# Will this change to a Trainium2 kernel pass its check?

The kernel runs 3 model parts in a row (loftr, citri, dsdec) on the 8 cores of one Trainium2 chip. It is written with Tile and Bass and kept as a source tree under src/, which a build step joins into one file. The check builds it, runs it in the instruction-level simulator with the race detector on, and compares the outputs with a reference. The source before the change passes.

## The change

~~~diff
--- a/src/citri/down.py
+++ b/src/citri/down.py
@@ -10,8 +10,9 @@
     k.nc.gpsimd.memset(a.pat[:, 0:6], 1.0).then_inc(k.pool, 1)
     k.nc.gpsimd.memset(a.pat[:, 6:7], 128.0).then_inc(k.pool, 1)
     k.nc.gpsimd.memset(a.pat[:, 7:14], 0.0).then_inc(k.pool, 1)
-    k.nc.sync.dma_start(out=a.brow[0:1, 0:2, :].rearrange("o i c -> o (i c)"), in_=k.ins["citri_b_down0"].rearrange("(o c) -> o c", o=1)).then_inc(k.small.bdown, 16)
     return n._replace(pool=n.pool + 3)
+def bias(k):
+    k.nc.sync.dma_start(out=k.a.brow[0:1, 0:2, :].rearrange("o i c -> o (i c)"), in_=k.ins["citri_b_down0"].rearrange("(o c) -> o c", o=1)).then_inc(k.small.bdown, 16)
 def rows(k, n, act):
     nc, a = k.nc, k.a
     out = [a.f32(BANK)[:, o * W:o * W + W] for o in range(8)]
--- a/src/citri/norm.py
+++ b/src/citri/norm.py
@@ -1,7 +1,7 @@
 from src.citri import conv
 from src.citri.config import ORDER, VEC
 from src.common import consts, norms
-def run(k, n, pe):
+def run(k, n, pe, wait, filled):
     nc, a = k.nc, k.a
     for i, (engine, copy, sem) in enumerate(((nc.scalar, nc.scalar.copy, k.act), (nc.vector, nc.vector.tensor_copy, k.dve), (nc.scalar, nc.scalar.copy, k.act))):
         engine.wait_ge(k.pe, pe - 2 + i)
@@ -12,10 +12,12 @@
     nc.tensor.wait_ge(k.act, n.act)
     nc.tensor.wait_ge(k.dve, n.dve)
     n = norms.mean(k, n, a.ones10[:], 2, 128, [a.ub[:, b, :] for b in range(8)], a.mu2[:])
-    consts.warm(k, 6, 24)
+    n = wait(n)
+    consts.warm(k, 6, 6)
     spans = (slice(0, 3), slice(3, 6), slice(6, 8))
     n = norms.center(k, n, [(src, a.c2[:, b, c], a.mu2[:, c], m) for i in range(3) for src, b, c, m in conv.parts(a, i)],
                      [(a.c2[:, s, :], a.c2q[:, s, :], 2 * i + 2) for i, s in enumerate(spans)])
+    n = filled(n)
     n = norms.deviation(k, n, a.ones10[:], 3, 128, [(a.c2q[:, b, :], n.act - 2 + b // 3) for b in range(8)], a.eps[:, 1:2], a.rs3[:])
     consts.warm(k, 6, 18)
     return norms.scale(k, n, a.c2, a.rs3[:], a.h3, 128, a.vc2, [VEC["g_a"] + b for b in ORDER])
--- a/src/citri/plan.py
+++ b/src/citri/plan.py
@@ -3,6 +3,6 @@
     "ones10 vc2 diag wup wdown wsq wex vr3 vc3 csb cs turn ub mu2 c2 c2q rs3 gb2 hid2 pat wq3 rot lat2 lat3 lat4 lat5 latT2 qs qpad whose "
 )
 PAIR = (
-    "ident brow pat y0o gb2 h3p psend vc2 wdown wsq ysb wuk wukT wkv lat3 lat4 lat5 latT3 latT4 latT5 "
+    "ident brow pat y0o gb2 h3p psend vc2 wdown wsq ysb wuk wukT wkv lat5 latT5 "
 )
 
--- a/src/common/arena.py
+++ b/src/common/arena.py
@@ -36,7 +36,7 @@
     ("x3f", [128, 8, 48], F32), ("x3", [128, 8, 48], BF), ("x3q", [128, 8, 48], BF), ("xg", [128, 16, 48], BF), ("r3", [128, 48], F32), ("r3c", [48, 1], F32),
     ("qn", [128, 2, 48], BF), ("qr", [64, 2, 48], BF), ("qs", [128, 8, 10, 6], BF), ("qall", [128, 8, 10, 6], BF), ("qpad", [128, 5, 6, 32], BF),
     ("kvs", [48, 72], BF), ("kvall", [6, 8, 72], BF), ("latn", [6, 576], BF), ("lsq", [6, 4], F32), ("krt", [64, 6], BF),
-    ("newT", [128, 5, 6], BF), ("P", [96, 2, 512], BF), ("smx", [96, 2, 8], F32), ("dg", [96, 2, 96], BF), ("PT", [128, 2, 4, 96], BF), ("pn", [96, 2, 6], BF), ("PTn", [6, 2, 96], BF), ("ctxT", [128, 4, 96], BF),
+    ("newT", [128, 5, 6], BF), ("P", [96, 2, 512], BF), ("smx", [96, 2, 8], F32), ("sown", [96, 2, 3], F32), ("snew", [96, 2], F32), ("dg", [96, 2, 96], BF), ("PT", [128, 2, 4, 96], BF), ("pn", [96, 2, 6], BF), ("PTn", [6, 2, 96], BF), ("ctxT", [128, 4, 96], BF),
     ("y2T", [128, 16, 48], BF), *((f"y2r{q}", [48, 512], BF) for q in range(4)), ("rotT", [64, 6, 512], BF),
 ]
 PSEND = [("psend", [128, 8, 128], BF)]
--- a/src/common/exchange.py
+++ b/src/common/exchange.py
@@ -6,7 +6,8 @@
             before()
         incs = [cc.remote_dma_broadcast_einops(dst, src, remote_sem=recv, **pattern) for (dst, src, pattern), recv in zip(moves, cc.sems)]
         for (dst, _, _), recv, inc in zip(moves, cc.sems, incs):
-            cc.wait_inc(recv, inc, acquire=[dst])
+            for _ in range(8):
+                cc.wait_inc(recv, inc // 8, acquire=[dst], block_collective=True)
         return cc.last_trigger
 GATHER = dict(repeat="R p f -> S p R f")
 def to_partner(k, ready, dst, src, there, credit=None):
--- a/src/common/softmax.py
+++ b/src/common/softmax.py
@@ -11,9 +11,8 @@
     nc.scalar.wait_ge(k.dve, dve)
     nc.scalar.activation(out=out, in_=src, func=AF.Exp, scale=scale, bias=stats[:, 1:2], accum_out=stats[:, 2:3]).then_inc(k.act, 1)
     return n._replace(act=n.act + 1)
-def late(k, n, src, stats, scale, pe, dve):
+def late(k, n, src, stats, scale, dve):
     nc = k.nc
-    nc.vector.wait_ge(k.pe, pe)
     nc.vector.wait_ge(k.dve, dve)
     nc.vector.tensor_scalar(stats[:, 3:4], src, stats[:, 0:1], -scale, OP.max, OP.mult).then_inc(k.dve, 1)
     nc.scalar.wait_ge(k.dve, n.dve + 1)
--- a/src/dsdec/cache.py
+++ b/src/dsdec/cache.py
@@ -17,13 +17,15 @@
             cols = [slice(128 * (2 * h + c), 128 * (2 * h + c) + 128) for c in range(2)]
             transposes.turn(k, pair[h], ((k.a.lat[first + i][:, j, cols[c]], c * 512 + j * 128) for c in range(2) for j in range(4))).then_inc(k.pe, 1)
     return n._replace(pe=n.pe + 2 * len(banks))
-def copied(k, n, first, banks, pe):
+def copied(k, n, first, banks, pe, alone=False):
     nc = k.nc
+    act, dve = (nc.scalar, nc.scalar.copy, k.act), (nc.vector, nc.vector.tensor_copy, k.dve)
     for i, (*pair, _, _) in enumerate(banks):
-        for h, (engine, copy, sem) in enumerate(((nc.scalar, nc.scalar.copy, k.act), (nc.vector, nc.vector.tensor_copy, k.dve))):
+        for h, (engine, copy, sem) in enumerate((dve if alone else act, dve)):
             engine.wait_ge(k.pe, pe + 2 * i + h + 1)
             copy(k.a.latT[first + i][:, 2 * h:2 * h + 2, :].rearrange("p c s -> p (c s)"), k.a.bf(pair[h])).then_inc(sem, 1)
-    return n._replace(act=n.act + len(banks), dve=n.dve + len(banks))
+    m = len(banks)
+    return n._replace(act=n.act + (0 if alone else m), dve=n.dve + (2 * m if alone else m))
 def latents(k, n, first, banks):
     banks = [(x, y, n.act + left, n.dve + left) for x, y, left in banks]
     return copied(k, turned(k, n, first, banks), first, banks, n.pe)
--- a/src/dsdec/latent.py
+++ b/src/dsdec/latent.py
@@ -18,9 +18,9 @@
     nc.vector.tensor_copy(a.krt[:], a.bf(0)[0:64, 24:30]).then_inc(k.dve, 1)
     nc.vector.tensor_copy(a.newT[:, 0:4, :], a.bf(0)[:, 0:24].rearrange("p (c b) -> p c b", c=4)).then_inc(k.dve, 1)
     return n._replace(pe=n.pe + 1, act=n.act + 3, dve=n.dve + 3)
-def rotary(k, n):
+def rotary(k, n, part):
     nc, a = k.nc, k.a
-    nc.tensor.wait_ge(k.dve, n.dve - 1)
+    nc.tensor.wait_ge(k.dve, part)
     nc.tensor.matmul(a.f32(1)[0:64, 0:6], a.turn[:], a.krt[:], start=True, stop=True).then_inc(k.pe, 1)
     nc.vector.wait_ge(k.pe, n.pe + 1)
     nc.vector.tensor_copy(a.newT[0:64, 4, :], a.f32(1)[0:64, 0:6]).then_inc(k.dve, 1)
--- a/src/dsdec/plan.py
+++ b/src/dsdec/plan.py
@@ -3,7 +3,7 @@
     "ident eps e2r sq sqb vc2 gl wex x3f x3 x3q xg vc3 r3 r3c ones10 wq3 wkv qn qr turn wukT rot rotT wuv0 wuv1 wuv2 wuv3 wgate wdown hid2 precv yT y0o y1T "
 )
 ATTEND = (
-    "ones5 ident eps qall qpad kvall latn lsq gc krt turn latT0 latT1 latT2 latT3 latT4 latT5 rotT newT P smx dg PT whose pn PTn lat0 lat1 lat2 lat3 lat4 lat5 ctxT wuv0 wuv1 wuv2 "
+    "ones5 ident eps qall qpad kvall latn lsq gc krt turn latT0 latT1 latT2 latT3 latT4 latT5 rotT newT P smx sown snew dg PT whose pn PTn lat0 lat1 lat2 lat3 lat4 lat5 ctxT wuv0 wuv1 wuv2 "
     "wuv3 wo3 wupg fall "
 )
 PROJECT = (
--- a/src/dsdec/scores.py
+++ b/src/dsdec/scores.py
@@ -1,3 +1,5 @@
+from src.common.gemm import product
+from src.common.ops import AX, OP
 BANKS, NEW = (4, 6), 5
 def pack(k, n):
     for h, (copy, sem) in enumerate(((k.nc.vector.tensor_copy, k.dve), (k.nc.scalar.copy, k.act))):
@@ -7,7 +9,7 @@
 def span(k, t):
     return k.a.f32(BANKS[t])[0:96, :]
 def new_span(k, t):
-    return k.a.f32(NEW)[0:96, t:t + 1]
+    return k.a.snew[:, t:t + 1]
 def past(k, n, t, parts):
     nc, a = k.nc, k.a
     for c in parts:
@@ -19,15 +21,18 @@
         ins.then_inc(k.pe, 1)
         n = n._replace(pe=n.pe + 1)
     return n
-def new(k, n):
+def new(k, n, keys):
     nc, a = k.nc, k.a
-    nc.tensor.wait_ge(k.dve, n.dve)
+    nc.tensor.wait_ge(k.dve, keys)
     for t in range(2):
-        for i in range(3):
-            b = 3 * t + i
-            for c in range(5):
-                p = 128 if c < 4 else 64
-                ins = nc.tensor.matmul(new_span(k, t)[32 * i:32 * i + 32], a.qpad[0:p, c, b, :], a.newT[0:p, c, b:b + 1], start=c == 0, stop=c == 4)
+        s = slice(3 * t, 3 * t + 3)
+        pieces = [(a.qpad[0:p, c, s, :].rearrange("p b r -> p (b r)"), a.newT[0:p, c, s]) for c, p in enumerate((128, 128, 128, 128, 64))]
+        ins = product(k, a.f32(NEW)[0:96, s], pieces)
     ins.then_inc(k.pe, 1)
-    return n._replace(pe=n.pe + 1)
+    nc.vector.wait_ge(k.pe, n.pe + 1)
+    own = a.whose[:, 0, 0:3].unsqueeze(1).broadcast_to([96, 2, 3])
+    nc.vector.tensor_tensor(a.sown[:], a.f32(NEW)[0:96, 0:6].rearrange("p (t i) -> p t i", t=2), own, OP.mult).then_inc(k.dve, 1)
+    nc.vector.wait_ge(k.dve, n.dve + 1)
+    nc.vector.tensor_reduce(a.snew[:], a.sown[:], AX.X, OP.add).then_inc(k.dve, 1)
+    return n._replace(pe=n.pe + 1, dve=n.dve + 2)
 
--- a/src/dsdec/weights.py
+++ b/src/dsdec/weights.py
@@ -5,8 +5,8 @@
     return softmax.maximum(k, n, span(k, t), k.a.smx[:, t, :], SCALE, pe)
 def powers(k, n, t, dve):
     return softmax.powers(k, n, span(k, t), k.a.P[:, t, :], k.a.smx[:, t, :], SCALE, dve)
-def late(k, n, t, pe, dve):
-    return softmax.late(k, n, new_span(k, t), k.a.smx[:, t, :], SCALE, pe, dve)
+def late(k, n, t, dve):
+    return softmax.late(k, n, new_span(k, t), k.a.smx[:, t, :], SCALE, dve)
 def factors(k, n, t, act):
     a = k.a
     return softmax.factors(k, n, a.smx[:, t, :], act, ((a.dg[:, t, :], a.ident[0:96, 0:96], 4), (a.pn[:, t, :], a.whose[:, t, :], 5)))
--- a/src/loftr/mlp.py
+++ b/src/loftr/mlp.py
@@ -3,7 +3,7 @@
 from src.loftr.config import NP, VEC
 from src.loftr.plan import WMDOWN, WMUP
 from src.common.gemm import block, product
-def norm(k, n):
+def norm(k, n, wait, filled):
     nc, a = k.nc, k.a
     half = [a.f32(5 + h)[:, 0:2 * NP].rearrange("p (b c) -> p b c", b=2) for h in range(2)]
     nc.vector.wait_ge(k.pe, n.pe - 1)
@@ -15,9 +15,10 @@
     nc.tensor.wait_ge(k.act, n.act)
     nc.tensor.wait_ge(k.dve, n.dve)
     n = norms.mean(k, n, a.ones5[:], 7, NP, [a.x1b[:, b, :] for b in range(4)], a.mu1[:])
-    consts.warm(k, 1, 16)
+    n = wait(n)
     n = norms.center(k, n, [(half[h], a.c1[:, 2 * h:2 * h + 2, :], a.mu1[:], 2) for h in range(2)],
                      [(a.c1[:, 2 * h:2 * h + 2, :], a.c1q[:, 2 * h:2 * h + 2, :], h + 1) for h in range(2)])
+    n = filled(n)
     n = norms.deviation(k, n, a.ones5[:], 0, NP, [(a.c1q[:, b, :], n.act - 1 + b // 2) for b in range(4)], a.eps[:, 0:1], a.rs2[:])
     consts.warm(k, 1, 16)
     return norms.scale(k, n, a.c1, a.rs2[:], a.h2, NP, a.vc1, [VEC["g_m"] + b for b in range(4)])
--- a/src/loftr/plan.py
+++ b/src/loftr/plan.py
@@ -4,6 +4,6 @@
     "gc csb lat0 lat1 latT0 latT1 "
 )
 DENSE = (
-    "ident e0 eps edge sall sn sd qT neg mixT x brow wo x1b ones5 mu1 c1 c1q rs2 h2 gb1 vc1 wmup hid1 wmdown y0c y0o "
+    "ident e0 eps edge latT3 latT4 sall sn sd qT neg mixT x brow wo x1b ones5 mu1 c1 c1q rs2 h2 gb1 vc1 wmup hid1 wmdown y0c y0o "
 )
 
--- a/src/schedule.py
+++ b/src/schedule.py
@@ -36,6 +36,12 @@
         n = state.blank(k, n)
         close(k, n, "state")
     return n
+def between(k, b, bank):
+    before = []
+    def wait(n):
+        before.append(n.pe)
+        return cache.turned(k, n, b, (bank,))
+    return wait, lambda n: cache.copied(k, n, b, (bank,), before[0], alone=True)
 def second(k, n):
     a = k.a
     with section(k, "dense", "0123", plan1.DENSE + plan2.DENSE, ("h3", 1, "h3 wuk", "4567"), ("y0r", 3, "y0r")):
@@ -53,17 +59,18 @@
         n = state.total(k, n)
         n = query.mix(k, n)
         n = o = oproj.run(k, n)
-        n = mlp.norm(k, n)
+        n = mlp.norm(k, n, *between(k, 3, (3, 4, 0, 0)))
         n = mlp.up(k, n)
         n = vectors.turn(k, n)
         n = mlp.down(k, n)
         stream.run(k, plan1.WMUP, load.weights(k, "w_mup", "w_mdown"))
         stream.run(k, plan2.WUP, load2.second(k, o.pe))
+        down.bias(k)
         n, ready = conv.edges(k, n)
         n = conv.run(k, n, ready, lambda n: out.copy(k, out.turn(k, n), n.pe + 1, k.mark.y0r))
         c = n.pe
         n = vectors.blank(k, n)
-        n = norm2.run(k, n, c)
+        n = norm2.run(k, n, c, *between(k, 4, (4, 5, 0, 0)))
         k.nc.vector.wait_ge(k.dve, n.dve)
         k.nc.vector.nop().then_inc(k.mark.h3, 1)
         n = u = up.run(k, n, True)
@@ -77,7 +84,7 @@
         load3.latent(k)
         n = vectors.pad(k, n, k.a.wgate)
         n = cache.keys(k, n, 4)
-        n = cache.latents(k, n, 3, ((6, 7, 0), (5, 4, 0), (6, 7, 1)))
+        n = cache.latents(k, n, 5, ((6, 7, 0),))
         before = n.act
         n = up.run(k, n, False, free, down.rows(k, n, before))
         n = n._replace(pe=n.pe + 1)
@@ -119,16 +126,16 @@
         n = u = scores.past(k, n, 0, range(5))
         n = latent.norm(k, n)
         n = scores.past(k, n, 1, range(2))
-        n = latent.rotary(k, n)
-        n = m = weights.maximum(k, n, 0, u.pe)
+        n = m = weights.maximum(k, n._replace(dve=n.dve), 0, u.pe)
+        n = r = latent.rotary(k, n, m.dve - 3)
+        n = e = weights.powers(k, n, 0, m.dve)
+        n = scores.new(k, n, r.dve)
         n = v = scores.past(k, n, 1, range(2, 5))
-        n = w = scores.new(k, n._replace(dve=m.dve - 2))._replace(dve=m.dve)
-        n = e = weights.powers(k, n, 0, m.dve)
-        n = q = weights.late(k, n, 0, w.pe, m.dve)
+        n = q = weights.late(k, n, 0, n.dve)
         n = x = weights.maximum(k, n, 1, v.pe)
         n = f = weights.factors(k, n, 0, q.act)
         n = weights.powers(k, n, 1, x.dve)
-        n = z = weights.late(k, n, 1, w.pe, x.dve)
+        n = z = weights.late(k, n, 1, x.dve)
         n = weights.turn(k, n, 0, f.dve)
         n = g = weights.factors(k, n, 1, z.act)
         n = weights.turn(k, n, 1, g.dve)
~~~

## Review

The change moves cache turns for latT3 and latT4 into the dense section, splits remote waits into eighths, and rewrites the new-key scores. This read of src/schedule.py is to find out the order of the sections and the calls around the altered lines.

~~~text
$ cat -n src/schedule.py | sed -n '1,80p'
1	from src.citri import conv, down, gate, pair, up
2	from src.citri import load as load2
3	from src.citri import norm as norm2
4	from src.citri import out as out2
5	from src.citri import plan as plan2
6	from src.common import consts, rows, stream
7	from src.common.kernel import START
8	from src.common.sections import close, section, solo
9	from src.dsdec import cache, context, final, latent, scores, vectors, weights
10	from src.dsdec import down as down3
11	from src.dsdec import load as load3
12	from src.dsdec import mlp as mlp3
13	from src.dsdec import oproj as oproj3
14	from src.dsdec import plan as plan3
15	from src.dsdec import query as query3
16	from src.loftr import kv, load, mlp, norm, oproj, out, query, state
17	from src.loftr import plan as plan1
18	def first(k):
19	    with section(k, "state", "01234567", plan1.STATE, ("state", 4, "ssend")):
20	        load.start(k)
21	        n = consts.fixed(k, START)
22	        k.nc.tensor.wait_ge(k.dve, 1)
23	        consts.warm(k, 3, 60)
24	        n, ready = norm.run(k, n)
25	        n = p = kv.project(k, n, ready)
26	        consts.warm(k, 5, 12)
27	        n = kv.counts(k, n)
28	        n = kv.activate(k, n, p.pe)
29	        n = kv.state(k, n, k.mark.state)
30	        n = query.project(k, n)
31	        n = cache.latents(k, n, 0, ((2, 3, 0), (6, 7, 0)))
32	        n = load2.taps(k, n)
33	        n = load2.columns(k, n)
34	        n = load.columns(k, n)
35	        n = consts.means(k, n)
36	        n = state.blank(k, n)
37	        close(k, n, "state")
38	    return n
39	def second(k, n):
40	    a = k.a
41	    with section(k, "dense", "0123", plan1.DENSE + plan2.DENSE, ("h3", 1, "h3 wuk", "4567"), ("y0r", 3, "y0r")):
42	        stream.behind(k, 1)
43	        n = vectors.columns(k, n)
44	        n = mlp.bias(k, n)
45	        n = norm2.bias(k, n)
46	        n = conv.diagonals(k, n, range(8))
47	        n = down.begin(k, n)
48	        stream.run(k, plan3.LAT[2], [load3.cache(k, 2)])
49	        stream.run(k, plan1.WO, load.weights(k, "w_o"))
50	        stream.run(k, plan3.LAT[3], [*(load3.cache(k, b) for b in range(3, 6)), load3.keys(k)])
51	        n = cache.latents(k, n, 2, ((1, 6, 0),))
52	        consts.warm(k, 5, 16)
53	        n = state.total(k, n)
54	        n = query.mix(k, n)
55	        n = o = oproj.run(k, n)
56	        n = mlp.norm(k, n)
57	        n = mlp.up(k, n)
58	        n = vectors.turn(k, n)
59	        n = mlp.down(k, n)
60	        stream.run(k, plan1.WMUP, load.weights(k, "w_mup", "w_mdown"))
61	        stream.run(k, plan2.WUP, load2.second(k, o.pe))
62	        n, ready = conv.edges(k, n)
63	        n = conv.run(k, n, ready, lambda n: out.copy(k, out.turn(k, n), n.pe + 1, k.mark.y0r))
64	        c = n.pe
65	        n = vectors.blank(k, n)
66	        n = norm2.run(k, n, c)
67	        k.nc.vector.wait_ge(k.dve, n.dve)
68	        k.nc.vector.nop().then_inc(k.mark.h3, 1)
69	        n = u = up.run(k, n, True)
70	        stream.run(k, plan3.WQ, load3.second(k, c))
71	        close(k, n, "dense")
72	    k.tc.no_sync_barrier()
73	    return n, [u.act - 3 + b for b in range(4)]
74	def half(k, n, free):
75	    with section(k, "pair", "0123", plan2.PAIR, ("gate", 3, "e2s hid2 wup wgate", "4567")):
76	        stream.behind(k, 2)
77	        load3.latent(k)
78	        n = vectors.pad(k, n, k.a.wgate)
79	        n = cache.keys(k, n, 4)
80	        n = cache.latents(k, n, 3, ((6, 7, 0), (5, 4, 0), (6, 7, 1)))
~~~

The dense section runs streams, latents 2, oproj, mlp.norm, conv, norm2.run and up.run in that order; the pair section follows with latents 3 to 5. This read of src/dsdec/cache.py is to find out which semaphores turned and copied wait on, and what each engine increments.

~~~text
$ cat -n src/dsdec/cache.py | sed -n '1,50p'
1	from src.common import stream
2	from src.dsdec.plan import LAT, ROT, WUK
3	from src.common import transposes
4	def keys(k, n, bank):
5	    nc, a = k.nc, k.a
6	    stream.wait(nc.tensor, k, WUK)
7	    transposes.turn(k, bank, ((a.wuk[:, c, h, :], h * 512 + c * 128) for h in range(2) for c in range(4))).then_inc(k.pe, 1)
8	    nc.vector.wait_ge(k.pe, n.pe + 1)
9	    nc.vector.tensor_copy(a.wukT[:].rearrange("p h c -> p (h c)"), a.bf(bank)).then_inc(k.dve, 1)
10	    return n._replace(pe=n.pe + 1, dve=n.dve + 1)
11	def turned(k, n, first, banks):
12	    for i, (*pair, act, dve) in enumerate(banks):
13	        for h in range(2):
14	            k.nc.tensor.wait_ge(*((k.dve, dve) if h else (k.act, act)))
15	            if h == 0:
16	                stream.wait(k.nc.tensor, k, LAT[first + i])
17	            cols = [slice(128 * (2 * h + c), 128 * (2 * h + c) + 128) for c in range(2)]
18	            transposes.turn(k, pair[h], ((k.a.lat[first + i][:, j, cols[c]], c * 512 + j * 128) for c in range(2) for j in range(4))).then_inc(k.pe, 1)
19	    return n._replace(pe=n.pe + 2 * len(banks))
20	def copied(k, n, first, banks, pe):
21	    nc = k.nc
22	    for i, (*pair, _, _) in enumerate(banks):
23	        for h, (engine, copy, sem) in enumerate(((nc.scalar, nc.scalar.copy, k.act), (nc.vector, nc.vector.tensor_copy, k.dve))):
24	            engine.wait_ge(k.pe, pe + 2 * i + h + 1)
25	            copy(k.a.latT[first + i][:, 2 * h:2 * h + 2, :].rearrange("p c s -> p (c s)"), k.a.bf(pair[h])).then_inc(sem, 1)
26	    return n._replace(act=n.act + len(banks), dve=n.dve + len(banks))
27	def latents(k, n, first, banks):
28	    banks = [(x, y, n.act + left, n.dve + left) for x, y, left in banks]
29	    return copied(k, turned(k, n, first, banks), first, banks, n.pe)
30	def rotary(k, n, banks):
31	    nc, a = k.nc, k.a
32	    stream.wait(nc.tensor, k, ROT)
33	    for i in range(3):
34	        bank = a.bf(banks[i])
35	        transposes.turn(k, banks[i], ((a.rot[:, 2 * i + b, j, :], b * 512 + j * 128) for b in range(2) for j in range(4))).then_inc(k.pe, 1)
36	        engine, copy, sem = ((nc.scalar, nc.scalar.copy, k.act) if i == 1 else (nc.vector, nc.vector.tensor_copy, k.dve))
37	        engine.wait_ge(k.pe, n.pe + i + 1)
38	        copy(a.rotT[:, 2 * i:2 * i + 2, :].rearrange("p b s -> p (b s)"), bank[0:64, :]).then_inc(sem, 1)
39	    return n._replace(pe=n.pe + 3, act=n.act + 1, dve=n.dve + 2)
~~~

turned waits on act and dve counts and stream LAT, copied waits on pe. Open hazards include the remote counts, now split in eighths in src/common/exchange.py. What do that file's lines set for waits?

~~~text
$ grep -rnE . src/common/exchange.py
1:from src.common.cores import CHIP_ARMS, engines, target
2:EVERY = [list(range(8))]
3:def broadcast(tc, *moves, before=None):
4:    with tc.collective(replica_groups=EVERY, shared_outs=[dst for dst, _, _ in moves], sems=len(moves)) as cc:
5:        if before:
6:            before()
7:        incs = [cc.remote_dma_broadcast_einops(dst, src, remote_sem=recv, **pattern) for (dst, src, pattern), recv in zip(moves, cc.sems)]
8:        for (dst, _, _), recv, inc in zip(moves, cc.sems, incs):
9:            cc.wait_inc(recv, inc, acquire=[dst])
10:        return cc.last_trigger
11:GATHER = dict(repeat="R p f -> S p R f")
12:def to_partner(k, ready, dst, src, there, credit=None):
13:    pool = k.nc.gpsimd
14:    for arm in pool.switch_core_id(n=CHIP_ARMS):
15:        other = target(arm, arm.logical % 8 ^ 1)
16:        assert engines(arm, arm.logical % 8 ^ 1) == 16
17:        for sem, value in ready:
18:            pool.wait_ge(sem, value)
19:        pool.remote_dma(dst, src, remote_sem=there, local_sem=k.sent.pair, **other)
20:        if credit:
21:            pool.remote_sem_update(remote_sem=credit, local_sem=k.sent.pair, **other)
~~~

The printed exchange lines pass the full remote count to wait_inc. The count hazard needs the library's rule. Where do lib/concourse files define wait_inc and block_collective?

~~~text
$ grep -rnE 'block_collective|def wait_inc' lib/concourse
(library or docs, not printed)
~~~

Bank hazard: turned for latent 3 writes banks 3 and 4. Which banks and counts does src/loftr/mlp.py use before and after that place?

~~~text
$ cat -n src/loftr/mlp.py | sed -n '1,70p'
1	from src.common import consts, norms, stream
2	from src.common.ops import AF, OP
3	from src.loftr.config import NP, VEC
4	from src.loftr.plan import WMDOWN, WMUP
5	from src.common.gemm import block, product
6	def norm(k, n):
7	    nc, a = k.nc, k.a
8	    half = [a.f32(5 + h)[:, 0:2 * NP].rearrange("p (b c) -> p b c", b=2) for h in range(2)]
9	    nc.vector.wait_ge(k.pe, n.pe - 1)
10	    nc.vector.tensor_copy(a.x1b[:, 0:2, :], half[0]).then_inc(k.dve, 1)
11	    nc.scalar.wait_ge(k.pe, n.pe)
12	    nc.scalar.copy(a.x1b[:, 2:4, :], half[1]).then_inc(k.act, 1)
13	    n = n._replace(act=n.act + 1, dve=n.dve + 1)
14	    consts.warm(k, 1, 6)
15	    nc.tensor.wait_ge(k.act, n.act)
16	    nc.tensor.wait_ge(k.dve, n.dve)
17	    n = norms.mean(k, n, a.ones5[:], 7, NP, [a.x1b[:, b, :] for b in range(4)], a.mu1[:])
18	    consts.warm(k, 1, 16)
19	    n = norms.center(k, n, [(half[h], a.c1[:, 2 * h:2 * h + 2, :], a.mu1[:], 2) for h in range(2)],
20	                     [(a.c1[:, 2 * h:2 * h + 2, :], a.c1q[:, 2 * h:2 * h + 2, :], h + 1) for h in range(2)])
21	    n = norms.deviation(k, n, a.ones5[:], 0, NP, [(a.c1q[:, b, :], n.act - 1 + b // 2) for b in range(4)], a.eps[:, 0:1], a.rs2[:])
22	    consts.warm(k, 1, 16)
23	    return norms.scale(k, n, a.c1, a.rs2[:], a.h2, NP, a.vc1, [VEC["g_m"] + b for b in range(4)])
24	def bias(k, n):
25	    k.nc.vector.wait_ge(k.act, n.act)
26	    k.nc.vector.tensor_copy(k.a.h2[:, :, NP:NP + 1], k.a.vc1[:, VEC["b_m"]:VEC["b_m"] + 4].unsqueeze(2)).then_inc(k.dve, 1)
27	    return n._replace(dve=n.dve + 1)
28	def up(k, n):
29	    nc, a = k.nc, k.a
30	    stream.wait(nc.tensor, k, WMUP)
31	    for o in range(8):
32	        out = a.f32(1 + o % 4)
33	        if o >= 4:
34	            nc.tensor.wait_ge(k.act, n.act + o - 3)
35	        product(k, out[:, 0:NP + 1], ((block(a.wmup, i, o), a.h2[:, i, :], *[(k.dve, n.dve - 3 + i)] * (o == 0)) for i in range(4))).then_inc(k.pe, 1)
36	        at = VEC["b_mup"] + o
37	        nc.vector.wait_ge(k.pe, n.pe + o + 1)
38	        nc.vector.tensor_tensor(a.gb1[:, o:o + 1], out[:, NP:NP + 1], a.vc1[:, at:at + 1], OP.add).then_inc(k.dve, 1)
39	        nc.scalar.wait_ge(k.dve, n.dve + o + 1)
40	        nc.scalar.activation(out=a.hid1[:, o, :], in_=out[:, 0:NP], func=AF.Gelu_apprx_tanh, bias=a.gb1[:, o:o + 1]).then_inc(k.act, 1)
41	    return n._replace(pe=n.pe + 8, act=n.act + 8, dve=n.dve + 8)
42	def down(k, n):
43	    nc, a = k.nc, k.a
44	    stream.wait(nc.tensor, k, WMDOWN)
45	    nc.scalar.preload_act_table_set("natural_log_exp_and_others")
46	    for o in range(4):
47	        at = (o % 2) * NP
48	        out = a.f32(5 + o // 2)[:, at:at + NP]
49	        ins = product(k, out, ((block(a.wmdown, i, o), a.hid1[:, i, :], *[(k.act, n.act - 7 + i)] * (o == 0)) for i in range(8)), start=False, shared=True)
50	        if o % 2:
51	            ins.then_inc(k.pe, 1)
52	    for o in range(4):
53	        src = a.f32(5 + o // 2)[:, (o % 2) * NP:(o % 2) * NP + NP]
54	        bias = a.vc1[:, VEC["b_mdown"] + o:VEC["b_mdown"] + o + 1]
55	        (nc.vector, nc.scalar)[o // 2].wait_ge(k.pe, n.pe + o // 2 + 1)
56	        if o < 2:
57	            nc.vector.tensor_scalar(a.y0c[:, o, :], src, bias, None, OP.add).then_inc(k.dve, 1)
58	        else:
59	            nc.scalar.activation(out=a.y0c[:, o, :], in_=src, func=AF.Identity, bias=bias).then_inc(k.act, 1)
60	    return n._replace(pe=n.pe + 2, act=n.act + 2, dve=n.dve + 2)
~~~

The second bank hazard is latent 4 turned into banks 4 and 5 in citri norm, after conv wrote PSUM. What does src/citri/norm.py read, count and wait for before the change, on each of its lines?

~~~text
$ grep -rnE . src/citri/norm.py
1:from src.citri import conv
2:from src.citri.config import ORDER, VEC
3:from src.common import consts, norms
4:def run(k, n, pe):
5:    nc, a = k.nc, k.a
6:    for i, (engine, copy, sem) in enumerate(((nc.scalar, nc.scalar.copy, k.act), (nc.vector, nc.vector.tensor_copy, k.dve), (nc.scalar, nc.scalar.copy, k.act))):
7:        engine.wait_ge(k.pe, pe - 2 + i)
8:        for src, b, c, m in conv.parts(a, i):
9:            copy(a.ub[:, b, c], src).then_inc(sem, 1)
10:    n = n._replace(act=n.act + 4, dve=n.dve + 2)
11:    consts.warm(k, 2, 8)
12:    nc.tensor.wait_ge(k.act, n.act)
13:    nc.tensor.wait_ge(k.dve, n.dve)
14:    n = norms.mean(k, n, a.ones10[:], 2, 128, [a.ub[:, b, :] for b in range(8)], a.mu2[:])
15:    consts.warm(k, 6, 24)
16:    spans = (slice(0, 3), slice(3, 6), slice(6, 8))
17:    n = norms.center(k, n, [(src, a.c2[:, b, c], a.mu2[:, c], m) for i in range(3) for src, b, c, m in conv.parts(a, i)],
18:                     [(a.c2[:, s, :], a.c2q[:, s, :], 2 * i + 2) for i, s in enumerate(spans)])
19:    n = norms.deviation(k, n, a.ones10[:], 3, 128, [(a.c2q[:, b, :], n.act - 2 + b // 3) for b in range(8)], a.eps[:, 1:2], a.rs3[:])
20:    consts.warm(k, 6, 18)
21:    return norms.scale(k, n, a.c2, a.rs3[:], a.h3, 128, a.vc2, [VEC["g_a"] + b for b in ORDER])
22:def bias(k, n):
23:    k.nc.vector.wait_ge(k.act, n.act)
24:    bias = k.a.vc2[:, VEC["b_a"]:VEC["b_a"] + 8].rearrange("p (h q) -> p q h", h=2)
25:    k.nc.vector.tensor_copy(k.a.h3[:, :, 128].rearrange("p (q h) -> p q h", h=2), bias).then_inc(k.dve, 1)
26:    return n._replace(dve=n.dve + 1)
~~~

In lib/concourse/tile.py the search pointed to lines 607 to 806 for wait_inc and block_collective. Hazard: eight waits each of an eighth of the count, each acquiring dst. Do these lines say which wait releases dst to readers?

~~~text
$ cat -n lib/concourse/tile.py | sed -n '725,804p'
(library or docs, not printed)
~~~

Bank hazard for latent 4 in banks 4 and 5: the reader of the half turned in conv.run must be known. What do the lines of src/loftr/out.py use as bank, engine and semaphore in turn and copy?

~~~text
$ grep -rnE . src/loftr/out.py
1:from src.citri.config import OWN_IN
2:from src.common import transposes
3:C = (150, 32)
4:PIECES = ((OWN_IN[0], 3, 0, 0), (C, 4, 0, 0), (OWN_IN[1], 4, 512, 32))
5:def turn(k, n):
6:    for (first, m), bank, at, _ in PIECES:
7:        ins = transposes.turn(k, bank, ((k.a.y0c[:, b, first:first + m], at + b * 128) for b in range(4)))
8:    ins.then_inc(k.pe, 1)
9:    return n._replace(pe=n.pe + 1)
10:def copy(k, n, pe, mark):
11:    k.nc.vector.wait_ge(k.pe, pe)
12:    for i, ((_, m), bank, at, row) in enumerate(PIECES):
13:        k.nc.vector.tensor_copy(k.a.y0r[row:row + m, min(i, 1), :], k.a.bf(bank)[:m, at:at + 512]).then_inc(mark, 1)
14:    return n
15:def places(k, every):
16:    return [[(every[96 + 116 * r:212 + 116 * r, :], k.a.y0r[0:116, 0, :]), (every[12 * r:12 * r + 12, :], k.a.y0r[32:44, 1, :]),
17:               (every[1024 + 32 * r:1056 + 32 * r, :], k.a.y0r[0:32, 1, :])] for r in range(8)]
~~~

The tile.py lines show that with block_collective=True the wait executes on Pool until the semaphore reaches the count, but not what a partial count orders. The wait_inc text refers to remote_wait_inc, whose counting rule it leaves out. Which lines of lib/concourse state remote_wait_inc's count, partial waits or semaphore races?

~~~text
$ grep -rnE 'remote_wait_inc|[Ss]emaphore race|[Ss]emaphoreRace|several waits|partial (count|arrival|wait)|intermediate' lib/concourse
(library or docs, not printed)
~~~

The exchange hazard also depends on callers of broadcast and wait_inc. Which files of src/ use broadcast, collective, whose or AX?

~~~text
$ grep -rnE 'broadcast\(|wait_inc|collective\(|a\.whose|whose\[|def product|AX\b|newT|latT\[|def warm' src
src/citri/gate.py:5:from src.common.ops import AF, AX, OP, spread
src/citri/gate.py:15:        nc.vector.tensor_reduce(a.ysb[:], y[:, :, :, 6], AX.X, OP.add).then_inc(k.dve, 1)
src/citri/gate.py:28:    exchange.broadcast(k.tc, (k.a.e2r[:], k.a.e2s[:], exchange.GATHER))
src/citri/gate.py:31:    nc.vector.tensor_reduce(a.sq[:, 0:1], a.e2r[:, :, SQ], AX.X, OP.add).then_inc(k.dve, 1)
src/common/arena.py:39:    ("newT", [128, 5, 6], BF), ("P", [96, 2, 512], BF), ("smx", [96, 2, 8], F32), ("dg", [96, 2, 96], BF), ("PT", [128, 2, 4, 96], BF), ("pn", [96, 2, 6], BF), ("PTn", [6, 2, 96], BF), ("ctxT", [128, 4, 96], BF),
src/common/gemm.py:1:def product(k, out, pieces, start=True, stop=True, shared=False):
src/common/consts.py:22:def warm(k, bank, count):
src/common/ops.py:5:AX = mybir.AxisListType
src/common/exchange.py:3:def broadcast(tc, *moves, before=None):
src/common/exchange.py:4:    with tc.collective(replica_groups=EVERY, shared_outs=[dst for dst, _, _ in moves], sems=len(moves)) as cc:
src/common/exchange.py:9:            cc.wait_inc(recv, inc, acquire=[dst])
src/common/softmax.py:1:from src.common.ops import AF, AX, OP
src/common/softmax.py:5:    nc.vector.reduce_max(stats[:, 0:1], src, AX.X).then_inc(k.dve, 1)
src/loftr/state.py:9:    exchange.broadcast(k.tc, (k.a.sall[:], k.a.ssend[:].rearrange("p g c -> p (g c)"), exchange.GATHER))
src/dsdec/latent.py:19:    nc.vector.tensor_copy(a.newT[:, 0:4, :], a.bf(0)[:, 0:24].rearrange("p (c b) -> p c b", c=4)).then_inc(k.dve, 1)
src/dsdec/latent.py:26:    nc.vector.tensor_copy(a.newT[0:64, 4, :], a.f32(1)[0:64, 0:6]).then_inc(k.dve, 1)
src/dsdec/query.py:61:    exchange.broadcast(k.tc, (k.a.kvall[:], k.a.kvs[:], dict(rearrange="R (S b) c -> S b R c")),
src/dsdec/mlp.py:45:    return exchange.broadcast(k.tc, (k.a.hidall[:], k.a.hid3[:].rearrange("p o t -> p (o t)"), exchange.GATHER))
src/dsdec/plan.py:6:    "ones5 ident eps qall qpad kvall latn lsq gc krt turn latT0 latT1 latT2 latT3 latT4 latT5 rotT newT P smx dg PT whose pn PTn lat0 lat1 lat2 lat3 lat4 lat5 ctxT wuv0 wuv1 wuv2 "
src/dsdec/vectors.py:32:    k.nc.vector.memset(a.whose[:], 0.0).then_inc(k.dve, 1)
src/dsdec/vectors.py:36:            k.nc.vector.memset(a.whose[32 * i:32 * i + 32, t, 3 * t + i:3 * t + i + 1], 1.0).then_inc(k.dve, 1)
src/dsdec/weights.py:12:    return softmax.factors(k, n, a.smx[:, t, :], act, ((a.dg[:, t, :], a.ident[0:96, 0:96], 4), (a.pn[:, t, :], a.whose[:, t, :], 5)))
src/dsdec/cache.py:25:            copy(k.a.latT[first + i][:, 2 * h:2 * h + 2, :].rearrange("p c s -> p (c s)"), k.a.bf(pair[h])).then_inc(sem, 1)
src/dsdec/scores.py:16:            keys = a.latT[b][:, c, :] if c < 4 else a.rotT[:, b, :]
src/dsdec/scores.py:30:                ins = nc.tensor.matmul(new_span(k, t)[32 * i:32 * i + 32], a.qpad[0:p, c, b, :], a.newT[0:p, c, b:b + 1], start=c == 0, stop=c == 4)
src/dsdec/oproj.py:5:    return exchange.broadcast(k.tc, (k.a.mixall[:], k.a.mixs[:].rearrange("p h b -> p (h b)"), exchange.GATHER))
src/dsdec/oproj.py:16:    exchange.broadcast(k.tc, (k.a.oall[:], k.a.os[:].rearrange("p i t -> p (i t)"), exchange.GATHER))
~~~

whose at vectors.py 32 to 36 marks column 3t+i, so the multiplication by columns 0 to 2 selects correctly. The search of lib/concourse gave race_detector.pyi line 42 as the SemaphoreRace class. What do the lines of this stub say of the conditions reported?

~~~text
$ cat -n lib/concourse/race_detector.pyi | sed -n '1,80p'
(library or docs, not printed)
~~~

The partial count remains open; the softmax counts also stay open, since rotary now waits for m.dve minus 3. How many dve steps does maximum add in src/common/softmax.py, and what does late read?

~~~text
$ grep -rnE . src/common/softmax.py
1:from src.common.ops import AF, AX, OP
2:def maximum(k, n, src, stats, scale, pe):
3:    nc = k.nc
4:    nc.vector.wait_ge(k.pe, pe)
5:    nc.vector.reduce_max(stats[:, 0:1], src, AX.X).then_inc(k.dve, 1)
6:    nc.vector.wait_ge(k.dve, n.dve + 1)
7:    nc.vector.tensor_scalar(stats[:, 1:2], stats[:, 0:1], -scale, None, OP.mult).then_inc(k.dve, 1)
8:    return n._replace(dve=n.dve + 2)
9:def powers(k, n, src, out, stats, scale, dve):
10:    nc = k.nc
11:    nc.scalar.wait_ge(k.dve, dve)
12:    nc.scalar.activation(out=out, in_=src, func=AF.Exp, scale=scale, bias=stats[:, 1:2], accum_out=stats[:, 2:3]).then_inc(k.act, 1)
13:    return n._replace(act=n.act + 1)
14:def late(k, n, src, stats, scale, pe, dve):
15:    nc = k.nc
16:    nc.vector.wait_ge(k.pe, pe)
17:    nc.vector.wait_ge(k.dve, dve)
18:    nc.vector.tensor_scalar(stats[:, 3:4], src, stats[:, 0:1], -scale, OP.max, OP.mult).then_inc(k.dve, 1)
19:    nc.scalar.wait_ge(k.dve, n.dve + 1)
20:    nc.scalar.activation(out=stats[:, 4:5], in_=stats[:, 0:1], func=AF.Exp, scale=scale, bias=stats[:, 3:4]).then_inc(k.act, 1)
21:    nc.scalar.activation(out=stats[:, 5:6], in_=src, func=AF.Exp, scale=scale, bias=stats[:, 3:4]).then_inc(k.act, 1)
22:    return n._replace(act=n.act + 2, dve=n.dve + 1)
23:def factors(k, n, stats, act, scaled):
24:    nc = k.nc
25:    nc.vector.wait_ge(k.act, act)
26:    nc.vector.scalar_tensor_tensor(stats[:, 6:7], stats[:, 2:3], stats[:, 4:5], stats[:, 5:6], OP.mult, OP.add).then_inc(k.dve, 1)
27:    nc.vector.wait_ge(k.dve, n.dve + 1)
28:    nc.vector.reciprocal(stats[:, 7:8], stats[:, 6:7]).then_inc(k.dve, 1)
29:    nc.vector.wait_ge(k.dve, n.dve + 2)
30:    for out, src, c in scaled:
31:        nc.vector.tensor_scalar(out, src, stats[:, 7:8], stats[:, c:c + 1], OP.mult, OP.mult).then_inc(k.dve, 1)
32:    return n._replace(dve=n.dve + 2 + len(scaled))
~~~

maximum adds two dve steps, so m.dve minus 3 is the krt copy at latent.py 18, one before the newT copy; these counts close. The library lines gave no rule for counts below a sum of unordered arrivals, so that point stays open and is weighed, not proved. What does the check report for the changed kernel?

## Verdict

1. latT3 and latT4 are turned in the dense section. In mlp.norm the PE has waited for n.act and n.dve (mlp.py 15-16) before banks 3 and 4; mlp.up overwrites them after n.dve (35), which includes the copies. Closed.
2. Latent 4 uses banks 4 and 5. out.copy reads bank 4 on DVE with a mark count (out.py 11-13), but the later ub copies on DVE are in the n.dve that PE awaits (norm.py 13). The h3 mark follows the DVE copies, so banks 4 to 7 are released afterwards. Likely closed by DVE order.
3. maximum adds two dve steps, so m.dve-3 is the krt copy; new waits for r.dve, and late waits for the snew sum. whose columns 0 to 2 select 32-row blocks (vectors.py 36). Closed.
4. Weightiest: exchange.py 9 announced the whole increment once, in a marker that itself executes nothing. Now Pool executes eight waits, at one to eight eighths. Eight senders' arrivals are unordered, so each of the first seven counts can be met by different increments; the last alone covers the sum. No line read states the detector's rule, so this is open, but it likely reports a semaphore race.

Forecast: semaphore race.

## The check

~~~text
tile_stack_loftr_citri_dsdec.py: 49 modules, 1636 lines
E   concourse.bass_interp.WorkerRaceCondition: Worker process crashed during simulation: 6 (exit code 1), 7 (exit code 1)
E   Worker 6 raised bass_rust.SemaphoreRace: Pool (I-645) waits for semaphore $167 collective_0_88 >= 2, which can be met by core 7 (I-639) (incremented it to 2) and also by core 5 (I-639) (incremented it to 4): on hardware the wait may pass after either.
E   (The other workers' errors are in this exception's `raised`, and on stderr.)
1 failed
~~~

## Finding the cause

The check named Pool I-645, a wait for 2 on collective_0_88 met by core 7 or core 5. Do the lines of check.log show the same report for the other worker?

~~~text
$ grep -rnE 'SemaphoreRace|waits for semaphore|Worker [0-9]|exchange\.py|RaceCondition' check.log
17:Worker 6 failed:
30:bass_rust.SemaphoreRace: Pool (I-645) waits for semaphore $167 collective_0_88 >= 2, which can be met by core 7 (I-639) (incremented it to 2) and also by core 5 (I-639) (incremented it to 4): on hardware the wait may pass after either.
31:Worker 7 failed:
44:bass_rust.SemaphoreRace: Pool (I-645) waits for semaphore $167 collective_0_88 >= 2, which can be met by core 7 (I-639) (incremented it to 2) and also by core 6 (I-639) (incremented it to 6): on hardware the wait may pass after either.
58:E   concourse.bass_interp.WorkerRaceCondition: Worker process crashed during simulation: 6 (exit code 1), 7 (exit code 1)
59:E   Worker 6 raised bass_rust.SemaphoreRace: Pool (I-645) waits for semaphore $167 collective_0_88 >= 2, which can be met by core 7 (I-639) (incremented it to 2) and also by core 5 (I-639) (incremented it to 4): on hardware the wait may pass after either.
~~~

Which exact lines of the changed src/common/exchange.py make that wait and its increments?

~~~text
$ cat -n src/common/exchange.py | sed -n '1,22p'
1	from src.common.cores import CHIP_ARMS, engines, target
2	EVERY = [list(range(8))]
3	def broadcast(tc, *moves, before=None):
4	    with tc.collective(replica_groups=EVERY, shared_outs=[dst for dst, _, _ in moves], sems=len(moves)) as cc:
5	        if before:
6	            before()
7	        incs = [cc.remote_dma_broadcast_einops(dst, src, remote_sem=recv, **pattern) for (dst, src, pattern), recv in zip(moves, cc.sems)]
8	        for (dst, _, _), recv, inc in zip(moves, cc.sems, incs):
9	            for _ in range(8):
10	                cc.wait_inc(recv, inc // 8, acquire=[dst], block_collective=True)
11	        return cc.last_trigger
12	GATHER = dict(repeat="R p f -> S p R f")
13	def to_partner(k, ready, dst, src, there, credit=None):
14	    pool = k.nc.gpsimd
15	    for arm in pool.switch_core_id(n=CHIP_ARMS):
16	        other = target(arm, arm.logical % 8 ^ 1)
17	        assert engines(arm, arm.logical % 8 ^ 1) == 16
18	        for sem, value in ready:
19	            pool.wait_ge(sem, value)
20	        pool.remote_dma(dst, src, remote_sem=there, local_sem=k.sent.pair, **other)
21	        if credit:
22	            pool.remote_sem_update(remote_sem=credit, local_sem=k.sent.pair, **other)
~~~

check.log lines 30 and 44 show the same wait for 2 on collective_0_88 in both crashed workers, and exchange.py lines 9 and 10 make it. Does one executed wait for the whole increment pass the check with the rest of the change in place?

The message names Pool instruction I-645, which waits for collective_0_88 to reach 2. On core 5 (worker 6) that count can be met by core 7, whose broadcast I-639 raised it to 2, or by core 5 itself, whose broadcast raised it to 4. On core 6 (worker 7) the log names core 7 again, raising it to 2, and core 6 itself, raising it to 6. Lines 9 and 10 of src/common/exchange.py bring it about: eight executed waits each announce inc // 8, so the first waits for 2 while the arrivals of the group add 2 at a time in no fixed order. A wait for the whole inc needs every arrival and so has no such ambiguity. The change set it off by the loop on line 9 together with block_collective=True, which made the partial counts executed Pool waits.

~~~diff
--- a/src/common/exchange.py
+++ b/src/common/exchange.py
@@ -6,8 +6,7 @@
             before()
         incs = [cc.remote_dma_broadcast_einops(dst, src, remote_sem=recv, **pattern) for (dst, src, pattern), recv in zip(moves, cc.sems)]
         for (dst, _, _), recv, inc in zip(moves, cc.sems, incs):
-            for _ in range(8):
-                cc.wait_inc(recv, inc // 8, acquire=[dst], block_collective=True)
+            cc.wait_inc(recv, inc, acquire=[dst], block_collective=True)
         return cc.last_trigger
 GATHER = dict(repeat="R p f -> S p R f")
 def to_partner(k, ready, dst, src, there, credit=None):
~~~

The semaphore race on collective_0_88 should go, because the wait on Pool needs the arrivals of the whole group. The executed wait stays, as do the moved latents and the new scores. The check likely passes, unless another hazard was hidden behind the first report.

~~~text
tile_stack_loftr_citri_dsdec.py: 49 modules, 1635 lines
Relative error of output 0 in the simulator: 2.717e-03
Relative error of output 1 in the simulator: 4.004e-03
Relative error of output 2 in the simulator: 4.575e-03
1 passed
~~~

## Why

In the changed src/common/exchange.py, broadcast called wait_inc eight times per semaphore, each time for inc // 8 and with block_collective=True. The check raised SemaphoreRace in workers 6 and 7: Pool instruction I-645 waited for collective_0_88 >= 2, a count that increments from different cores could meet. In worker 6 these were core 7, raising the semaphore to 2, and core 5, raising it to 4. One wait for the whole inc, still with block_collective=True and with the rest of the change kept, passed. That run clears the executed wait as such and points to the split; eight split waits without block_collective were not run.

In these runs of broadcast, executed waits announced in eighths of inc failed, while one announcement of the whole inc held, without block_collective in the source before the change and with it in the version that passed.

Read before the verdict: src/schedule.py:1-80, src/dsdec/cache.py:1-50, src/loftr/mlp.py:1-70, lib/concourse/tile.py:725-804, lib/concourse/race_detector.pyi:1-80.
